# Will this change to a Trainium2 kernel pass its check?

The kernel runs 3 model parts in a row (commandr, nemotron, minicpmd) on the 8 cores of one Trainium2 chip. It is written with Tile and Bass and kept as a source tree under src/, which a build step joins into one file. The check builds it, runs it in the instruction-level simulator with the race detector on, and compares the outputs with a reference. The source before the change passes.

## The change

~~~diff
--- a/src/commandr/layer.py
+++ b/src/commandr/layer.py
@@ -86,8 +86,7 @@
         r.gather_rows(everyone, mine)
         filler.fill(4)
     k.stream.release(everyone.bitcast(BF)[0:1, 0:16])
-def last_piece(k, b):
+def last_buffers(b):
     i = NEXT_OWN % 2
-    with Round(k, [b.recv[i][:]], 1) as r:
-        r.scatter(b.recv[i][:], b.part[i][:])
+    return b.recv[i][:], b.part[i][:]
 
--- a/src/commandr/plan.py
+++ b/src/commandr/plan.py
@@ -49,6 +49,8 @@
         + [(f"c.{part}.wide", TT * P * 2, "start", "c.qkv") for part in ("cos", "sin")],
     ),
     **pack(LOW + 69, [("c.ynat", TT * OWN * P * 2, "c.sum", "n.write")]),
-    **pack(LOW + 45, [(f"c.all{t}", CORES * OWN * P * 2, "n.write", "n.write") for t in range(TT)]),
+    **pack(LOW + 12, [("c.all0", CORES * OWN * P * 2, "m.attn", "m.attn")]),
+    **pack(LOW + 22, [("c.all1", CORES * OWN * P * 2, "m.attn", "m.attn")]),
+    **pack(LOW + 33, [("c.all2", CORES * OWN * P * 2, "m.attn", "m.attn")]),
 }
 
--- a/src/commandr/write.py
+++ b/src/commandr/write.py
@@ -1,4 +1,4 @@
-from src.commandr.config import D, OWN, TT
+from src.commandr.config import OWN, TT
 from src.common import transpose
 from src.common.hw import BF, CORES, P
 def flips(k, b, banks):
@@ -12,11 +12,8 @@
         jobs.append((0.4, start, lambda tt=tt, box=box: k.nc.scalar.copy(out=b.ynat[:, tt, :, :], in_=box[0][:])))
     return jobs
 def pairs(k, b):
-    b.full = [k.arena.get(f"c.all{tt}", [P, CORES, OWN * P], BF) for tt in range(TT)]
-    return [(b.full[tt][:], b.ynat[:, tt, :, :].rearrange("p j d -> p (j d)")) for tt in range(TT)]
+    b.full = [k.arena.get(f"c.all{tt}", [P, OWN, CORES, P], BF) for tt in range(TT)]
+    return [(b.full[tt][:, j, :, :], b.ynat[:, tt, j, :]) for tt in range(TT) for j in range(OWN)]
 def save(k, b, out, tt):
-    rows = out[tt * P : (tt + 1) * P, :]
-    for j in range(OWN):
-        dst = rows[:, j * D // OWN : (j + 1) * D // OWN].rearrange("p (r d) -> p r d", d=P)
-        k.nc.sync.dma_start(out=dst, in_=b.full[tt][:, :, j * P : (j + 1) * P], cond=k.root)
+    k.nc.sync.dma_start(out=out[tt * P : (tt + 1) * P, :], in_=b.full[tt][:].rearrange("p j r d -> p (j r d)"), cond=k.root)
 
--- a/src/common/exchange.py
+++ b/src/common/exchange.py
@@ -3,12 +3,18 @@
     def __init__(self, k, outs, sends):
         self.k, self.used = k, 0
         self.guard = k.tc.collective(replica_groups=GROUP, shared_outs=list(outs), sems=sends)
-    def __enter__(self):
+    def open(self):
         self.cc = self.guard.__enter__()
         return self
+    def close(self):
+        assert self.used == len(self.cc.sems)
+        self.guard.__exit__(None, None, None)
+    def __enter__(self):
+        return self.open()
     def __exit__(self, *error):
-        assert error[0] or self.used == len(self.cc.sems)
-        return self.guard.__exit__(*error)
+        if error[0]:
+            return self.guard.__exit__(*error)
+        self.close()
     def _send(self, dst, src, held=False, **form):
         sem = self.cc.sems[self.used]
         self.used += 1
--- a/src/minicpmd/final.py
+++ b/src/minicpmd/final.py
@@ -3,17 +3,18 @@
 from src.common.hw import ALU, BF, CORES, P
 from src.minicpmd.config import B, D, KT
 SHARE = KT * B // CORES
-def reduce(k, b, send, bank, fill):
-    nc = k.nc
-    recv = k.arena.get("m.recv4", [P, CORES, SHARE], BF)
+def open_round(k, b):
+    b.recv4 = k.arena.get("m.recv4", [P, CORES, SHARE], BF)
+    b.sums = k.arena.get("m.sums", [P, CORES, SHARE], BF)
+    return Round(k, [b.recv4[:], b.sums[:]], 2).open()
+def reduce(k, b, r, send, bank, fill):
     mine = k.arena.get("m.mine", [P, SHARE], BF)
-    b.sums = k.arena.get("m.sums", [P, CORES, SHARE], BF)
-    with Round(k, [recv[:], b.sums[:]], 2) as r:
-        r.scatter(recv[:], send[:].rearrange("p (s f) -> p s f", s=CORES))
-        fill()
-        ps = handover.fold(k, bank, recv)
-        nc.vector.tensor_copy(out=mine[:], in_=ps[:])
-        r.gather(b.sums[:], mine[:])
+    r.scatter(b.recv4[:], send[:].rearrange("p (s f) -> p s f", s=CORES))
+    fill()
+    ps = handover.fold(k, bank, b.recv4)
+    k.nc.vector.tensor_copy(out=mine[:], in_=ps[:])
+    r.gather(b.sums[:], mine[:])
+    r.close()
 def store(k, b, x4, out, banks):
     nc = k.nc
     y = k.arena.get("m.y", [P, KT * B], BF)
--- a/src/minicpmd/layer.py
+++ b/src/minicpmd/layer.py
@@ -23,27 +23,30 @@
     k.nc.gpsimd.memset(b.qrot[:], 0.0)
 def attend(k, b, turn):
     x = b.x[:].rearrange("p j r b -> p (j r) b")[:, 0:KT, :]
+    b.recv = k.arena.get("m.recv", [P, CORES, SLOT], BF)
+    r = Round(k, [b.recv[:]], 1).open()
     h = norm(k, x, ("m.sq", "m.h", "m.rstd"), b.g_a, 4)
     k.stream.hold()
     kv = queries.project(k, b, h, (0, 1, 2, 3))
     b.send = k.arena.get("m.send", [P, CORES, SLOT], BF)
     queries.send(k, b, kv, (0, 1, 2, 3))
-    b.recv = k.arena.get("m.recv", [P, CORES, SLOT], BF)
-    with Round(k, [b.recv[:]], 1) as r:
-        r.scatter(b.recv[:], b.send[:])
+    r.scatter(b.recv[:], b.send[:])
+    r.close()
     k.stream.release(b.recv[0:1, 7, 0:16])
     turn(0)
     attention.run(k, b, ((0, 2), 4, 5, (6, 7)), turn)
 def finish(k, b, fills):
+    r = mix.open_round(k, b)
     ffn.prepare(k, b)
-    mix.values(k, b, 4)
+    mix.values(k, b, r, 4)
     fills[0]()
-    mix.project(k, b, 5, fills[1])
+    mix.project(k, b, r, 5, fills[1])
     x4 = b.x4[:].rearrange("p q (j b) -> p (q j) b", b=B)
     h = norm(k, x4, ("m.sq4", "m.h4", "m.rstd4"), b.g_m, 6)
+    r = final.open_round(k, b)
     ffn.hidden(k, b, h, (0, 1))
     send = k.arena.get("m.send4", [P, KT * B], BF)
     ffn.down(k, b, send[:], 2)
-    final.reduce(k, b, send, 4, fills[2])
+    final.reduce(k, b, r, send, 4, fills[2])
     final.store(k, b, x4, k.outs[2], (5, 6, 7))
 
--- a/src/minicpmd/mix.py
+++ b/src/minicpmd/mix.py
@@ -2,7 +2,11 @@
 from src.common.exchange import Round
 from src.common.hw import ALU, BF, CORES, F32, P
 from src.minicpmd.config import B, HEADS, LT, OK, OT, SEQ
-def values(k, b, bank):
+def open_round(k, b):
+    b.mixed = k.arena.get("m.recv2", [P, CORES, OK * SEQ], BF)
+    b.parts = k.arena.get("m.recv3", [P, CORES, OT * B], BF)
+    return Round(k, [b.mixed[:], b.parts[:]], 2).open()
+def values(k, b, r, bank):
     ps = k.arena.bank("mval", [P, HEADS // 2, 2, SEQ], F32, bank)
     w = [k.stream[f"m.uv.{c}"] for c in range(LT)]
     for hp in range(HEADS // 2):
@@ -12,10 +16,8 @@
     for i, rows in enumerate((slice(0, 64), slice(64, P))):
         src = ps[rows, :, i, :].unsqueeze(1).to_broadcast([64, CORES // 2, 2 * OK, SEQ])
         k.nc.vector.tensor_copy(out=send[rows, :, :, :], in_=src)
-    b.mixed = k.arena.get("m.recv2", [P, CORES, OK * SEQ], BF)
-    with Round(k, [b.mixed[:]], 1) as r:
-        r.scatter(b.mixed[:], send[:].rearrange("p a (h k) b -> p (a h) (k b)", h=2))
-def project(k, b, bank, fill):
+    r.scatter(b.mixed[:], send[:].rearrange("p a (h k) b -> p (a h) (k b)", h=2))
+def project(k, b, r, bank, fill):
     ps = k.arena.bank("mo", [P, OT, B], F32, bank)
     w = k.stream["m.o"]
     for j in range(OT):
@@ -23,9 +25,9 @@
     k.stream.free("m.o")
     send = k.arena.get("m.send3", [P, OT, B], BF)
     k.nc.vector.tensor_copy(out=send[:], in_=ps[:])
-    recv = k.arena.get("m.recv3", [P, CORES, OT * B], BF)
-    with Round(k, [recv[:]], 1) as r:
-        r.gather(recv[:], send[:].rearrange("p j b -> p (j b)"))
+    recv = b.parts
+    r.gather(recv[:], send[:].rearrange("p j b -> p (j b)"))
+    r.close()
     k.stream.release(recv[0:1, 7, 0:16])
     fill()
     b.x4 = k.arena.get("m.x4", [P, CORES // 2, OT * B], F32)
--- a/src/nemotron/layer.py
+++ b/src/nemotron/layer.py
@@ -48,25 +48,28 @@
     qkv.turn_values(k, b, 2)
     fill(2)
     attention.run(k, b, ((0, 2), (6, 7), 0), lambda: fill(4))
-def middle(k, b, norm, fill):
+def open_middle(k, b, norm, more):
     get = k.arena.get
     b.mixed = get("n.mixed", [P, CORES, HEADS, TOKENS], BF)
+    b.x1 = get("n.x1", [P, CORES, OWN * TOKENS], BF)
+    b.rows = norm.rows_buffers()
+    return Round(k, [b.mixed[:], b.x1[:], b.rows[1], more], 4).open()
+def middle(k, b, r, norm, fill):
+    get = k.arena.get
     b.own1 = get("n.own1", [P, OWN, TOKENS], F32)
     send = get("n.send", [P, OWN, TOKENS], BF)
-    b.x1 = get("n.x1", [P, CORES, OWN * TOKENS], BF)
-    mine, everyone = norm.rows_buffers()
-    with Round(k, [b.mixed[:], b.x1[:], everyone], 3) as r:
-        r.gather(b.mixed[:].rearrange("p r g t -> p r (g t)"), b.mixT[:].rearrange("p g t -> p (g t)"))
-        fill(3)
-        for j in range(OWN):
-            ps = mlp.project(k, b, j, j % 2)
-            k.nc.vector.tensor_tensor(out=b.own1[:, j, :], in0=ps[:], in1=b.own0[:, j, 0:TOKENS], op=ALU.add)
-            k.nc.scalar.copy(out=send[:, j, :], in_=b.own1[:, j, :])
-            norm.add(send[:, j, :])
-        r.gather(b.x1[:], send[:].rearrange("p j t -> p (j t)"))
-        norm.rows()
-        r.gather_rows(everyone, mine)
-        fill(3)
+    mine, everyone = b.rows
+    r.gather(b.mixed[:].rearrange("p r g t -> p r (g t)"), b.mixT[:].rearrange("p g t -> p (g t)"))
+    fill(3)
+    for j in range(OWN):
+        ps = mlp.project(k, b, j, j % 2)
+        k.nc.vector.tensor_tensor(out=b.own1[:, j, :], in0=ps[:], in1=b.own0[:, j, 0:TOKENS], op=ALU.add)
+        k.nc.scalar.copy(out=send[:, j, :], in_=b.own1[:, j, :])
+        norm.add(send[:, j, :])
+    r.gather(b.x1[:], send[:].rearrange("p j t -> p (j t)"))
+    norm.rows()
+    r.gather_rows(everyone, mine)
+    fill(3)
     k.stream.release(everyone.bitcast(BF)[0:1, 0:16])
 def feed(k, b, between):
     get = k.arena.get
@@ -77,16 +80,18 @@
     mlp.up(k, b, (0, 1, 2, 3, 4), between)
     k.stream.hold()
     mlp.down_first(k, b, (0, 1, 2))
-def hand_over(k, b, x_next, landing, first, fill):
-    recv = k.arena.get("n.recvA", [P, CORES, OWN * NEXT], BF)
+def open_hand_over(k, b, landing):
+    b.recvA = k.arena.get("n.recvA", [P, CORES, OWN * NEXT], BF)
+    return Round(k, [b.recvA[:], landing], 2).open()
+def hand_over(k, b, r, x_next, landing, first, fill):
     b.next = k.arena.get("n.next", [P, OWN, NEXT], BF)
-    with Round(k, [recv[:], landing], 2) as r:
-        r.scatter(recv[:], b.partA[:].rearrange("p s j t -> p s (j t)"))
-        first()
-        fill(4)
-        ps = handover.fold(k, 4, recv)
-        k.nc.vector.tensor_tensor(out=b.next[:], in0=ps[:].rearrange("p (j t) -> p j t", t=NEXT), in1=b.own1[:, :, 0:NEXT], op=ALU.add)
-        r.gather(landing, b.next[:].rearrange("p j t -> p (j t)"))
+    r.scatter(b.recvA[:], b.partA[:].rearrange("p s j t -> p s (j t)"))
+    first()
+    fill(4)
+    ps = handover.fold(k, 4, b.recvA)
+    k.nc.vector.tensor_tensor(out=b.next[:], in0=ps[:].rearrange("p (j t) -> p j t", t=NEXT), in1=b.own1[:, :, 0:NEXT], op=ALU.add)
+    r.gather(landing, b.next[:].rearrange("p j t -> p (j t)"))
+    r.close()
     fill(4)
     k.stream.release(landing[0:1, 7, 0:16])
     k.nc.vector.tensor_copy(out=x_next[:], in_=landing.rearrange("p r (j t) -> p j r t", t=NEXT))
--- a/src/nemotron/write.py
+++ b/src/nemotron/write.py
@@ -19,11 +19,10 @@
         ps = transpose.blocks(k, "nflip", bank, [b.yT[:, j, t * P : t * P + rows] for j in range(OWN)], rows)
         k.nc.scalar.copy(out=b.ynat[0:rows, t, :, :], in_=ps[:])
 def pairs(k, b):
-    b.full = [k.arena.get(f"n.out{t}", [P, CORES, OWN * P], BF) for t in range(TT)]
-    return [(b.full[t][:], b.ynat[:, t, :, :].rearrange("p j d -> p (j d)")) for t in range(TT)]
+    b.full = [k.arena.get(f"n.out{t}", [P, OWN, CORES, P], BF) for t in range(TT)]
+    return [(b.full[t][:, j, :, :], b.ynat[:, t, j, :]) for t in range(TT) for j in range(OWN)]
 def save(k, b, out, t):
     rows = min(P, TOKENS - t * P)
-    for j in range(OWN):
-        dst = out[t * P : t * P + rows, j * CORES * P : (j + 1) * CORES * P].rearrange("p (r d) -> p r d", d=P)
-        k.nc.sync.dma_start(out=dst, in_=b.full[t][0:rows, :, j * P : (j + 1) * P], cond=k.root)
+    src = b.full[t][0:rows, :, :, :].rearrange("p j r d -> p (j r d)")
+    k.nc.sync.dma_start(out=out[t * P : t * P + rows, :], in_=src, cond=k.root)
 
--- a/src/schedule.py
+++ b/src/schedule.py
@@ -69,11 +69,14 @@
         commandr.hand_over(k, c, n.x0, norm, filler)
         n.own0 = c.yT
         nemotron.normalize(k, n, n.x0[:].rearrange("p j r t -> p (j r) t"), norm, "a", 1, fill)
+        norm = nemotron.column_norm(k, 5)
+        recv, part = commandr.last_buffers(c)
+        r = nemotron.open_middle(k, n, norm, recv)
         nemotron.attend(k, n, fill)
         filler.drain()
-        commandr.last_piece(k, c)
-        norm = nemotron.column_norm(k, 2)
-        nemotron.middle(k, n, norm, fill)
+        nemotron.middle(k, n, r, norm, fill)
+        r.scatter(recv, part)
+        r.close()
         nemotron.normalize(k, n, n.x1[:].rearrange("p r (j t) -> p (r j) t", t=TOKENS), norm, "m", 3, fill)
         def last():
             commandr.add_up(k, c, 3, (6,))
@@ -83,15 +86,20 @@
             minicpmd.prepare(k, m)
             filler.add(queries.absorb_weights(k, m, 6))
             filler.add(n_mlp.down_rest(k, n, (6, 7)))
+        landing = k.arena.get("m.xin", [P, CORES, OWN * NEXT], BF)
+        r = nemotron.open_hand_over(k, n, landing[:])
         nemotron.feed(k, n, last)
         m.x = k.arena.get("m.x", [P, OWN, CORES, NEXT], BF)
-        landing = k.arena.get("m.xin", [P, CORES, OWN * NEXT], BF)
-        nemotron.hand_over(k, n, m.x, landing[:], save, fill)
+        nemotron.hand_over(k, n, r, m.x, landing[:], save, fill)
         fill(6)
         def turn_cache(s):
             if s == 0:
                 filler.drain()
                 n_write.scatter(k, n)
+                root.send(k, c_write.pairs(k, c))
+            if s == 3:
+                for tt in range(TT):
+                    c_write.save(k, c, outs[0], tt)
             if s < SEQ:
                 for job in cache.flips(k, s, (6, 7)):
                     job[1]()
@@ -101,10 +109,8 @@
             n_write.add(k, n, (6, 7))
             n_write.flip(k, n, 6)
         def to_root():
-            root.send(k, c_write.pairs(k, c) + n_write.pairs(k, n))
+            root.send(k, n_write.pairs(k, n))
         def saves():
-            for tt in range(TT):
-                c_write.save(k, c, outs[0], tt)
             for t in range(N_TT):
                 n_write.save(k, n, outs[1], t)
         minicpmd.finish(k, m, (turn_rest, to_root, saves))
~~~

## Review

The diff moves the tiles c.all0, c.all1 and c.all2 to new offsets in src/commandr/plan.py and opens rounds earlier in src/schedule.py. In which order do the rounds, the fillers and the sends run around the hunks?

~~~text
$ cat -n src/schedule.py | sed -n '30,109p'
30	def setup(tc, ins, outs, stack):
31	    k = SimpleNamespace(tc=tc, nc=tc.nc, ins=ins, outs=outs)
32	    k.arena = Arena(tc, stack, {**SHARED, **COMMANDR, **NEMOTRON, **MINICPMD})
33	    at, size, _, _ = k.arena.plan["ring"]
34	    k.stream = Stream(k, at, size)
35	    stack.enter_context(tc.manual_schedule())
36	    k.consts = Consts(k, (EPS, M_EPS))
37	    return k
38	def run(tc, ins, outs):
39	    with ExitStack() as stack:
40	        k = setup(tc, ins, outs, stack)
41	        filler = Filler()
42	        fill = filler.fill
43	        norms.tables(k)
44	        head = c_loads.start(k)
45	        c = commandr.start(k, head[:2])
46	        k.stream.push(head[2:])
47	        n, m = nemotron.constants(k), minicpmd.constants(k)
48	        c.angles.widen()
49	        k.consts.more()
50	        k.consts.crot = k.consts.selection("crot", P, rope.interleaved)
51	        k.stream.push(c_loads.ffn(k) + sum((c_loads.out(k, j) for j in range(C_OWN)), []))
52	        k.sync_pid = k.nc.sync.partition_id()
53	        k.root = k.sync_pid < 1
54	        k.stream.push(n_loads.qkv(k) + n_loads.proj(k) + n_loads.up(k) + n_loads.down(k))
55	        caches = [m_loads.cache(k, s) for s in range(SEQ)]
56	        k.stream.push(m_loads.queries(k) + caches[0] + caches[1] + m_loads.mix(k) + caches[2] + caches[3] + m_loads.ffn(k))
57	        k.pid = k.nc.gpsimd.partition_id()
58	        n.angles.widen()
59	        k.consts.nrot = k.consts.selection("nrot", P, rope.halves(32))
60	        m.turn = turn.make(k, m.tables)
61	        commandr.project(k, c)
62	        def constants():
63	            nemotron.turn_constants(k, n, 5)
64	            minicpmd.turn_constants(k, m, 4)
65	        commandr.feed(k, c, constants)
66	        norms.tables(k)
67	        n.x0 = k.arena.get("n.x0", [P, OWN, CORES, TOKENS], BF)
68	        norm = nemotron.column_norm(k, 0)
69	        commandr.hand_over(k, c, n.x0, norm, filler)
70	        n.own0 = c.yT
71	        nemotron.normalize(k, n, n.x0[:].rearrange("p j r t -> p (j r) t"), norm, "a", 1, fill)
72	        nemotron.attend(k, n, fill)
73	        filler.drain()
74	        commandr.last_piece(k, c)
75	        norm = nemotron.column_norm(k, 2)
76	        nemotron.middle(k, n, norm, fill)
77	        nemotron.normalize(k, n, n.x1[:].rearrange("p r (j t) -> p (r j) t", t=TOKENS), norm, "m", 3, fill)
78	        def last():
79	            commandr.add_up(k, c, 3, (6,))
80	            filler.add(c_write.flips(k, c, (5,)))
81	            filler.drain()
82	        def save():
83	            minicpmd.prepare(k, m)
84	            filler.add(queries.absorb_weights(k, m, 6))
85	            filler.add(n_mlp.down_rest(k, n, (6, 7)))
86	        nemotron.feed(k, n, last)
87	        m.x = k.arena.get("m.x", [P, OWN, CORES, NEXT], BF)
88	        landing = k.arena.get("m.xin", [P, CORES, OWN * NEXT], BF)
89	        nemotron.hand_over(k, n, m.x, landing[:], save, fill)
90	        fill(6)
91	        def turn_cache(s):
92	            if s == 0:
93	                filler.drain()
94	                n_write.scatter(k, n)
95	            if s < SEQ:
96	                for job in cache.flips(k, s, (6, 7)):
97	                    job[1]()
98	                    job[2]()
99	        minicpmd.attend(k, m, turn_cache)
100	        def turn_rest():
101	            n_write.add(k, n, (6, 7))
102	            n_write.flip(k, n, 6)
103	        def to_root():
104	            root.send(k, c_write.pairs(k, c) + n_write.pairs(k, n))
105	        def saves():
106	            for tt in range(TT):
107	                c_write.save(k, c, outs[0], tt)
108	            for t in range(N_TT):
109	                n_write.save(k, n, outs[1], t)
~~~

The diff opens rounds before the work that precedes their sends, through Round in src/common/exchange.py. How does that file take semaphores, hand out destinations and end a round?

~~~text
$ cat -n src/common/exchange.py | sed -n '1,70p'
1	from src.common.hw import GROUP
2	class Round:
3	    def __init__(self, k, outs, sends):
4	        self.k, self.used = k, 0
5	        self.guard = k.tc.collective(replica_groups=GROUP, shared_outs=list(outs), sems=sends)
6	    def __enter__(self):
7	        self.cc = self.guard.__enter__()
8	        return self
9	    def __exit__(self, *error):
10	        assert error[0] or self.used == len(self.cc.sems)
11	        return self.guard.__exit__(*error)
12	    def _send(self, dst, src, held=False, **form):
13	        sem = self.cc.sems[self.used]
14	        self.used += 1
15	        inc = self.cc.remote_dma_broadcast_einops(dst, src, remote_sem=sem, **form)
16	        if held:
17	            return lambda: self.cc.wait_inc(sem, inc, acquire=[dst], block_collective=True)
18	        self.cc.wait_inc(sem, inc, acquire=[dst])
19	    def gather(self, dst, src, held=False):
20	        return self._send(dst, src, held, repeat="R p f -> S p R f")
21	    def gather_rows(self, dst, src):
22	        return self._send(dst, src, repeat="R p f -> S (R p) f")
23	    def scatter(self, dst, src):
24	        return self._send(dst, src, rearrange="R p S f -> S p R f")
~~~

The diff gives c.all0, c.all1 and c.all2 new offsets with new life phases. Which tiles do the plans in src/ place, at which offsets and phases, and where is pack defined?

~~~text
$ grep -rnE 'pack\(|LOW =|LOW=|"m\.attn"|def pack' src
src/nemotron/plan.py:7:    **pack(CONST + 6.5, [("n.columns", 4 * KT * 4, "start", "end"), ("n.cos", TOKENS * 2, "start", "end"), ("n.sin", TOKENS * 2, "start", "end")]),
src/nemotron/plan.py:8:    **pack(
src/nemotron/plan.py:14:    **pack(LOW + 24, [("n.x0", WIDE, "c.out0", "n.norm1")]),
src/nemotron/plan.py:15:    **pack(
src/nemotron/plan.py:32:    **pack(LOW + 24, [("n.x1", WIDE, "n.proj", "n.norm2")]),
src/nemotron/plan.py:33:    **pack(LOW + 33, [("n.h", WIDE, "n.norm1", "n.qkv")]),
src/nemotron/plan.py:34:    **pack(LOW + 33, [("n.h2", WIDE, "n.norm2", "n.up")]),
src/nemotron/plan.py:35:    **pack(LOW + 33, [("n.partB", KT * LATE * 2, "n.down", "n.sum")]),
src/nemotron/plan.py:36:    **pack(LOW + 42, [("n.mixT", HEADS * TOKENS * 2, "n.norm1", "n.proj")]),
src/nemotron/plan.py:37:    **pack(LOW + 33, [("n.mixed", WIDE, "n.attn", "n.proj")]),
src/nemotron/plan.py:38:    **pack(
src/nemotron/plan.py:48:    **pack(
src/nemotron/plan.py:58:    **pack(LOW, [("n.send", ROWS * 2, "n.attn", "n.norm2"), ("n.own1", ROWS * 4, "n.attn", "n.sum")]),
src/nemotron/plan.py:59:    **pack(LOW + 4, [("n.recvB", KT * LATE * 2, "n.sum", "n.sum")]),
src/nemotron/plan.py:60:    **pack(LOW + 20, [("n.ynat", TT * OWN * P * 2, "n.sum", "n.write")]),
src/nemotron/plan.py:61:    **pack(LOW + 8, [(f"n.out{t}", CORES * OWN * P * 2, "n.write", "n.write") for t in range(TT)]),
src/commandr/plan.py:5:    **pack(
src/commandr/plan.py:14:    **pack(LOW, [("c.hT", KT * TOKENS * 2, "start", "c.ffn")]),
src/commandr/plan.py:15:    **pack(LOW, [(f"c.{name}{i}", CORES * TOKENS * 2, "c.out0", "c.sum") for name in ("part", "recv") for i in range(2)]),
src/commandr/plan.py:16:    **pack(
src/commandr/plan.py:35:    **pack(
src/commandr/plan.py:44:    **pack(LOW + 59.25, [("c.yT", OWN * TOKENS * 2, "c.out0", "c.write")]),
src/commandr/plan.py:45:    **pack(
src/commandr/plan.py:51:    **pack(LOW + 69, [("c.ynat", TT * OWN * P * 2, "c.sum", "n.write")]),
src/commandr/plan.py:52:    **pack(LOW + 45, [(f"c.all{t}", CORES * OWN * P * 2, "n.write", "n.write") for t in range(TT)]),
src/common/stages.py:21:    "m.attn",
src/common/plan.py:3:def pack(base, rows):
src/common/plan.py:9:SHARED = pack(
src/minicpmd/plan.py:5:    **pack(
src/minicpmd/plan.py:15:    **pack(LOW + 62.25, [("m.x", CORES * 96 * 2, "n.up", "m.mix"), ("m.recv", CORES * SLOT * 2, "n.up", "m.attn")]),
src/minicpmd/plan.py:16:    **pack(
src/minicpmd/plan.py:29:    **pack(LOW + 60.5, [("m.xin", CORES * 96 * 2, "n.down", "m.q")]),
src/minicpmd/plan.py:30:    **pack(LOW + 53.25, [("m.pT", SEQ * ST * HEADS * 2, "m.attn", "m.attn")]),
src/minicpmd/plan.py:31:    **pack(
src/minicpmd/plan.py:34:            ("m.pnew", SEQ * HEADS * 2, "n.down", "m.attn"),
src/minicpmd/plan.py:35:            ("m.top", SEQ * HEADS * 2, "n.down", "m.attn"),
src/minicpmd/plan.py:36:            ("m.max", SEQ * 4, "n.down", "m.attn"),
src/minicpmd/plan.py:37:            ("m.dg", SEQ * HEADS * 2, "n.down", "m.attn"),
src/minicpmd/plan.py:38:            ("m.rinv", 2 * HEADS * 4, "n.down", "m.attn"),
src/minicpmd/plan.py:42:    **pack(LOW + 65, [("m.qrot", 4 * SEQ * HEADS * 2, "n.down", "m.attn"), ("m.latrow", SEQ * LAT * 2, "n.down", "m.attn")]),
(42 lines in all)
~~~

The grep showed n.h and n.mixed both at LOW + 33, and n.x0 and n.x1 both at LOW + 24, with different phases; the schedule hunk opens n.mixed before attend. exchange.py waits per send and enters the collective once. Which sizes, offsets and phases do the nemotron tiles have?

~~~text
$ cat -n src/nemotron/plan.py | sed -n '1,64p'
1	from src.common.hw import CORES, P
2	from src.common.plan import CONST, LOW, pack
3	from src.nemotron.config import HEADS, KT, LATE, NEXT, OWN, TOKENS, TT, UT
4	ROWS = OWN * TOKENS
5	WIDE = KT * TOKENS * 2
6	BUFFERS = {
7	    **pack(CONST + 6.5, [("n.columns", 4 * KT * 4, "start", "end"), ("n.cos", TOKENS * 2, "start", "end"), ("n.sin", TOKENS * 2, "start", "end")]),
8	    **pack(
9	        LOW + 65,
10	        [("n.rows", P * 2, "start", "c.ffn")]
11	        + [(f"n.{part}.table", TT * 32 * 2, "start", "c.ffn") for part in ("cos", "sin")]
12	        + [(f"n.{part}.wide", TT * P * 2, "start", "c.ffn") for part in ("cos", "sin")],
13	    ),
14	    **pack(LOW + 24, [("n.x0", WIDE, "c.out0", "n.norm1")]),
15	    **pack(
16	        LOW + 24,
17	        [
18	            ("n.qraw", HEADS * TOKENS * 2, "c.out1", "n.attn"),
19	            ("n.kraw", TOKENS * 2, "c.out1", "n.attn"),
20	            ("n.qT", HEADS * TOKENS * 2, "c.out1", "n.attn"),
21	            ("n.kT", TOKENS * 2, "c.out1", "n.attn"),
22	            ("n.v", TT * P * 2, "c.out1", "n.attn"),
23	            ("n.pA", HEADS * P * 2, "c.out1", "n.attn"),
24	            ("n.pB", HEADS * TOKENS * 2, "c.out1", "n.attn"),
25	            ("n.pTA", HEADS * TOKENS * 2, "c.out1", "n.attn"),
26	            ("n.pTB", HEADS * 64 * 2, "c.out1", "n.attn"),
27	            ("n.vraw", TOKENS * 2, "c.out1", "n.attn"),
28	            ("n.soft", 64, "c.out1", "n.attn"),
29	            ("n.rtmp", 2 * TOKENS * 4, "c.out1", "n.attn"),
30	        ],
31	    ),
32	    **pack(LOW + 24, [("n.x1", WIDE, "n.proj", "n.norm2")]),
33	    **pack(LOW + 33, [("n.h", WIDE, "n.norm1", "n.qkv")]),
34	    **pack(LOW + 33, [("n.h2", WIDE, "n.norm2", "n.up")]),
35	    **pack(LOW + 33, [("n.partB", KT * LATE * 2, "n.down", "n.sum")]),
36	    **pack(LOW + 42, [("n.mixT", HEADS * TOKENS * 2, "n.norm1", "n.proj")]),
37	    **pack(LOW + 33, [("n.mixed", WIDE, "n.attn", "n.proj")]),
38	    **pack(
39	        LOW + 62.25,
40	        [
41	            ("n.sq", OWN * TOKENS * 4, "c.out0", "n.norm2"),
42	            ("n.mine", 2 * TOKENS * 4, "c.out0", "n.norm2"),
43	            ("n.all", 2 * TOKENS * 4, "c.out0", "n.norm2"),
44	            ("n.mean", TOKENS * 4, "c.out0", "n.norm2"),
45	            ("n.rstd", TOKENS * 4, "c.out0", "n.norm2"),
46	        ],
47	    ),
48	    **pack(
49	        LOW + 45,
50	        [
51	            ("n.hid", UT * TOKENS * 2, "n.up", "n.down"),
52	            ("n.partA", KT * NEXT * 2, "n.up", "n.hand"),
53	            ("n.recvA", KT * NEXT * 2, "n.up", "n.hand"),
54	            ("n.yT", ROWS * 2, "n.up", "m.mix"),
55	            ("n.next", OWN * NEXT * 2, "n.up", "n.hand"),
56	        ],
57	    ),
58	    **pack(LOW, [("n.send", ROWS * 2, "n.attn", "n.norm2"), ("n.own1", ROWS * 4, "n.attn", "n.sum")]),
59	    **pack(LOW + 4, [("n.recvB", KT * LATE * 2, "n.sum", "n.sum")]),
60	    **pack(LOW + 20, [("n.ynat", TT * OWN * P * 2, "n.sum", "n.write")]),
61	    **pack(LOW + 8, [(f"n.out{t}", CORES * OWN * P * 2, "n.write", "n.write") for t in range(TT)]),
62	}
~~~

The schedule lines 71 to 76 call normalize, attend and middle, and the hunk puts open_middle between normalize and attend. Which tiles does attend still take after that point?

~~~text
$ cat -n src/nemotron/layer.py | sed -n '1,60p'
1	from types import SimpleNamespace
2	from src.common import handover, norms, rope
3	from src.common.exchange import Round
4	from src.common.hw import ALU, BF, CORES, F32, P
5	from src.common.vectors import Vectors
6	from src.nemotron import attention, mlp, qkv
7	from src.nemotron.config import D, EPS, HEADS, KT, LATE, NEXT, ORDER, OWN, TOKENS, TT, UT
8	GROUPS = [slice(i, i + 3) for i in range(0, KT, 3)]
9	def spread(tile):
10	    return [tile[:, 0:32], tile[:, 32:64]]
11	def constants(k):
12	    b = SimpleNamespace()
13	    b.vectors = Vectors(k, "n", {v: k.ins[f"nemotron_{v}"] for v in ("g_a", "b_a", "g_m", "b_m")})
14	    b.angles = rope.Angles(k, "n", {n: k.ins[f"nemotron_{n}"] for n in ("cos", "sin")}, TOKENS, spread, (1.0, 0.0))
15	    return b
16	def turn_constants(k, b, bank):
17	    b.columns = b.vectors.turn(bank)
18	    b.cos, b.sin = b.angles.turn(bank)
19	def column_norm(k, bank):
20	    return norms.ColumnNorm(k, "n", OWN, TOKENS, bank)
21	def normalize(k, b, x, norm, which, bank, fill):
22	    b.h = k.arena.get({"a": "n.h", "m": "n.h2"}[which], [P, KT, TOKENS], BF)
23	    mean, rstd = (k.arena.get(f"n.{v}", [P, TOKENS], F32)[:] for v in ("mean", "rstd"))
24	    norm.finish(bank, mean, rstd, D, EPS)
25	    fill(2)
26	    order = range(KT) if which == "a" else ORDER
27	    norms.column_scale(k, x, b.h, mean, rstd, b.columns[f"g_{which}"], b.columns[f"b_{which}"], GROUPS, order)
28	def attend(k, b, fill):
29	    get = k.arena.get
30	    b.qraw = get("n.qraw", [P, HEADS, TOKENS], BF)
31	    b.kraw = get("n.kraw", [P, TOKENS], BF)
32	    b.qT = get("n.qT", [P, HEADS, TOKENS], BF)
33	    b.kT = get("n.kT", [P, TOKENS], BF)
34	    b.v = get("n.v", [P, TT, P], BF)
35	    b.vraw = get("n.vraw", [P, TOKENS], BF)
36	    b.pA = get("n.pA", [P, HEADS, P], BF)
37	    b.pB = get("n.pB", [P, HEADS, TOKENS], BF)
38	    b.pTA = get("n.pTA", [P, HEADS, TOKENS], BF)
39	    b.pTB = get("n.pTB", [P, HEADS, TOKENS - P], BF)
40	    b.rtmp = get("n.rtmp", [P, 2, TOKENS], F32)
41	    soft = get("n.soft", [P, 2, 2, HEADS], F32)
42	    b.soft = soft[:].rearrange("p u a h -> p u a h")
43	    b.mixT = get("n.mixT", [P, HEADS, TOKENS], BF)
44	    k.stream.hold()
45	    qkv.project(k, b, (0, 1, 2))
46	    fill(2)
47	    qkv.rotate(k, b, (3, 6, 7))
48	    qkv.turn_values(k, b, 2)
49	    fill(2)
50	    attention.run(k, b, ((0, 2), (6, 7), 0), lambda: fill(4))
51	def middle(k, b, norm, fill):
52	    get = k.arena.get
53	    b.mixed = get("n.mixed", [P, CORES, HEADS, TOKENS], BF)
54	    b.own1 = get("n.own1", [P, OWN, TOKENS], F32)
55	    send = get("n.send", [P, OWN, TOKENS], BF)
56	    b.x1 = get("n.x1", [P, CORES, OWN * TOKENS], BF)
57	    mine, everyone = norm.rows_buffers()
58	    with Round(k, [b.mixed[:], b.x1[:], everyone], 3) as r:
59	        r.gather(b.mixed[:].rearrange("p r g t -> p r (g t)"), b.mixT[:].rearrange("p g t -> p (g t)"))
60	        fill(3)
~~~

The schedule builds Arena from the plans and the hunks call k.arena.get earlier. How does the arena place a tile?

~~~text
$ grep -rnE . src/common/arena.py
1:from src.common.hw import BANK, KB, width
2:from src.common.stages import INDEX
3:SBUF_BYTES = 207 * KB
4:BANKS = 8
5:def check(plan):
6:    rows = sorted(plan.items(), key=lambda row: row[1][0])
7:    for i, (name, (at, size, first, last)) in enumerate(rows):
8:        assert at % 32 == 0 and 0 <= at and at + size <= SBUF_BYTES, (name, at, size)
9:        assert INDEX[first] <= INDEX[last], name
10:        for other, (at2, _, first2, last2) in rows[i + 1 :]:
11:            if at2 >= at + size:
12:                break
13:            apart = INDEX[last] < INDEX[first2] or INDEX[last2] < INDEX[first]
14:            assert apart, f"{name} and {other} share bytes while both live"
15:class Arena:
16:    def __init__(self, tc, stack, plan):
17:        check(plan)
18:        self.plan = plan
19:        self.taken = set()
20:        self.sbuf = stack.enter_context(tc.sbuf_pool(name="arena", bufs=1))
21:        self.psum = stack.enter_context(tc.psum_pool(name="banks", bufs=1))
22:        self.count = 0
23:    def unique(self, name):
24:        self.count += 1
25:        return f"{name.replace('.', '_')}_{self.count}"
26:    def get(self, name, shape, dtype, part=0):
27:        at, size, _, _ = self.plan[name]
28:        need = width(dtype)
29:        for n in shape[1:]:
30:            need *= n
31:        assert part + need <= size, (name, shape, part + need, size)
32:        return self.at(name, shape, dtype, at + part)
33:    def at(self, name, shape, dtype, offset):
34:        label = self.unique(name)
35:        return self.sbuf.tile(list(shape), dtype, name=label, tag=label, offset=offset)
36:    def bank(self, name, shape, dtype, bank):
37:        need = width(dtype)
38:        for n in shape[1:]:
39:            need *= n
40:        assert bank * BANK + need <= BANKS * BANK, (name, bank, need)
(42 lines in all)
~~~

The plan puts n.x1 and n.qraw at LOW + 24, n.h and n.mixed at LOW + 33; attend takes n.qraw and its kin after open_middle has taken n.x1. The arena does not fix an order of take and release. Where does the library decide how an overlapping tile waits?

~~~text
$ grep -rnE 'def (collective|tile|release|_release|manual_schedule|alloc|_alloc|sbuf_pool|tile_pool|wait_inc|_wait_release|__enter__|__exit__)|overlap|shared_outs|[Dd]eadlock' lib/concourse
(library or docs, not printed)
~~~

The schedule hunk takes n.x1 and n.mixed before attend, and exchange.py passes them as shared_outs. Where do the docs speak of shared outputs and overlapping offsets?

~~~text
$ grep -rnE 'shared_outs|[Oo]verlap|[Dd]eadlock|offset=|released|manual_schedule' docs
(library or docs, not printed)
~~~

The library grep named no deciding line. The docs grep pointed to docs/trainium-docs/programming-models/02-tile.md lines 29 to 62. There, from which event does an overlapping tile become live, and what happens when the earlier tile is still read or written?

~~~text
$ cat -n docs/trainium-docs/programming-models/02-tile.md | sed -n '44,120p'
(library or docs, not printed)
~~~

The hunk in src/schedule.py enters a collective with n.mixed and n.x1 as shared_outs before attend. What does 02-tile.md say that entering a collective does to the tiles in shared_outs?

~~~text
$ grep -rnE 'collective\(|shared_outs|block_collective|acquire=|peers|handshake' docs/trainium-docs/programming-models/02-tile.md
(library or docs, not printed)
~~~

02-tile.md lines 48 and 87 tell that a first write on shared bytes waits for the last use of the tiles written earlier, and that shared_outs lists tiles for the permitting signal. Where does the library handle shared_outs at the collective's entry?

~~~text
$ grep -rnE shared_outs lib/concourse
(library or docs, not printed)
~~~

The grep showed shared_outs handled in lib/concourse/tile.py, with the collective's body around lines 2329 to 2528 and shared_aps formed at line 2429. On those lines, is the ready signal traced at entry, and is it a write or a release of n.x1 and n.mixed?

~~~text
$ cat -n lib/concourse/tile.py | sed -n '2450,2529p'
(library or docs, not printed)
~~~

The lines showed a ready signal traced at entry with release=shared_aps (tile.py:2482-2487), usually its first step; they did not show if it counts as a write. n.x1 and n.qraw share LOW + 24, n.mixed and n.h share LOW + 33. Both scatters, the commandr buffers, the banks and the c.all bytes are still open. Does the early opening of the middle round stop the build?

## Verdict

1. The change opens the middle round, with n.mixed, n.x1 and the norm rows as shared outputs, before nemotron.attend instead of in middle (src/schedule.py hunk).
2. Before, middle took n.mixed and n.x1 after attend (src/nemotron/layer.py:51-58), so the ready signal followed the uses of n.qraw, n.kraw, n.qT, n.v and n.h.
3. Now the signal is traced first. lib/concourse/tile.py:2482-2487 gives it release=shared_aps, which likely makes it a use of n.x1 that claims its bytes.
4. n.x1 and n.qraw both begin at LOW + 24 (src/nemotron/plan.py:14-32). The plan separates them by phases, n.proj against c.out1 to n.attn, but check in src/common/arena.py compares only bytes and phases and does not see the call order.
5. 02-tile.md:48 makes a first write wait for the last use of tiles written earlier on its bytes. The first write of n.qraw in attend then waits for the last use of n.x1, after middle's gather. That gather needs n.mixT, and so attend and n.qraw. This is a cycle.
6. n.mixed and n.h share LOW + 33: the signal likely waits for the last read of n.h as well. Whether that adds to the cycle is open.
7. Open and weighed lower: the new c.all bytes, the later last_piece scatter, bank 5 of the norm, and the other early rounds. If the signal did not claim n.x1, a data race would be the alternative.

Forecast: deadlock.

## The check

~~~text
tile_stack_commandr_nemotron_minicpmd.py: 51 modules, 1973 lines
E   concourse.bass_interp.DeadlockException: Deadlock detected!
E   Tile n_vraw_257_2678 (needed by I-2810, InstTensorCopy from src/nemotron/qkv.py:21) is waiting for a slot of tag 'n_vraw_257' (without tag= or offset=, a tile's tag is its name) of pool 'arena' (bufs=1); live tiles on the bytes of that tag's free slots: n_x1_249_2668.
E   Tile n_kraw_253_2674 (needed by I-2809, InstTensorCopy from src/nemotron/qkv.py:20) is waiting for a slot of tag 'n_kraw_253' (without tag= or offset=, a tile's tag is its name) of pool 'arena' (bufs=1); live tiles on the bytes of that tag's free slots: n_x1_249_2668.
E   If tiles on the same bytes must be live at the same time, give one of them other bytes, for example with offset= or a larger ring window.
Core 0 deadlocked waiting for tile slot n_vraw_257_2678 (space=SB, bytes=49152, tag=Some("n_vraw_257_arena_95")) in I-2810
Core 0 deadlocked waiting for tile slot n_kraw_253_2674 (space=SB, bytes=49152, tag=Some("n_kraw_253_arena_95")) in I-2809
(cores stuck: [0]; every core's waits and its program are in check.log)
1 failed
~~~

## Finding the cause

The build stopped: n.vraw and n.kraw wait for a slot on bytes that n.x1 holds. Offset LOW + 24 is the meeting point. Which commandr tiles lie near, and with which phases?

~~~text
$ cat -n src/commandr/plan.py | sed -n '1,57p'
1	from src.commandr.config import FT, HEADS, KT, OWN, TOKENS, TT
2	from src.common.hw import CORES, P
3	from src.common.plan import CONST, LOW, pack
4	BUFFERS = {
5	    **pack(
6	        CONST + 2,
7	        [
8	            ("c.columns", KT * 4, "start", "end"),
9	            ("c.cos", TOKENS * 2, "start", "end"),
10	            ("c.sin", TOKENS * 2, "start", "end"),
11	            ("c.stats", 1024, "start", "c.qkv"),
12	        ],
13	    ),
14	    **pack(LOW, [("c.hT", KT * TOKENS * 2, "start", "c.ffn")]),
15	    **pack(LOW, [(f"c.{name}{i}", CORES * TOKENS * 2, "c.out0", "c.sum") for name in ("part", "recv") for i in range(2)]),
16	    **pack(
17	        LOW + 24,
18	        [
19	            ("c.qraw", HEADS * TOKENS * 2, "start", "c.attn"),
20	            ("c.kraw", TOKENS * 2, "start", "c.attn"),
21	            ("c.qT", HEADS * TOKENS * 2, "start", "c.attn"),
22	            ("c.kT", TOKENS * 2, "start", "c.attn"),
23	            ("c.v", TT * P * 2, "start", "c.attn"),
24	            ("c.p0", TOKENS * 2, "start", "c.attn"),
25	            ("c.p1", TOKENS * 2, "start", "c.attn"),
26	            ("c.pT0", TT * TOKENS * 2, "start", "c.attn"),
27	            ("c.pT1", TT * TOKENS * 2, "start", "c.attn"),
28	            ("c.soft", 96, "start", "c.attn"),
29	            ("c.rtmp", HEADS * P * 4, "start", "c.attn"),
30	            ("c.ktmp", P * 4, "start", "c.attn"),
31	            ("c.gate0", TOKENS * 4, "start", "c.ffn"),
32	            ("c.gate1", TOKENS * 4, "start", "c.ffn"),
33	        ],
34	    ),
35	    **pack(
36	        LOW + 45,
37	        [
38	            ("c.mixT", HEADS * TOKENS * 2, "start", "c.out1"),
39	            ("c.hidT", FT * TOKENS * 2, "start", "c.out1"),
40	            ("c.xcol", TT * OWN * P * 2, "start", "c.ffn"),
41	            ("c.xT", OWN * TOKENS * 2, "start", "c.sum"),
42	        ],
43	    ),
44	    **pack(LOW + 59.25, [("c.yT", OWN * TOKENS * 2, "c.out0", "c.write")]),
45	    **pack(
46	        LOW + 59.25,
47	        [("c.rows", P * 2, "start", "c.qkv")]
48	        + [(f"c.{part}.table", TT * 64 * 2, "start", "c.qkv") for part in ("cos", "sin")]
49	        + [(f"c.{part}.wide", TT * P * 2, "start", "c.qkv") for part in ("cos", "sin")],
50	    ),
51	    **pack(LOW + 69, [("c.ynat", TT * OWN * P * 2, "c.sum", "n.write")]),
52	    **pack(LOW + 12, [("c.all0", CORES * OWN * P * 2, "m.attn", "m.attn")]),
53	    **pack(LOW + 22, [("c.all1", CORES * OWN * P * 2, "m.attn", "m.attn")]),
54	    **pack(LOW + 33, [("c.all2", CORES * OWN * P * 2, "m.attn", "m.attn")]),
55	}
~~~

The plan names phases such as n.proj and c.sum. In which order do the stages stand, so that lifetimes can be compared with n.x1?

~~~text
$ cat -n src/common/stages.py | sed -n '1,40p'
1	ORDER = (
2	    "start",
3	    "c.qkv",
4	    "c.attn",
5	    "c.ffn",
6	    "c.out0",
7	    "n.norm1",
8	    "c.out1",
9	    "c.sum",
10	    "n.qkv",
11	    "n.attn",
12	    "n.proj",
13	    "c.write",
14	    "n.norm2",
15	    "n.up",
16	    "n.down",
17	    "n.hand",
18	    "m.cache",
19	    "m.q",
20	    "n.sum",
21	    "m.attn",
22	    "m.mix",
23	    "n.write",
24	    "m.ffn",
25	    "m.final",
26	    "end",
27	)
28	INDEX = {name: i for i, name in enumerate(ORDER)}
~~~

pack and LOW come from src/common/plan.py, as the import line of the plans shows. How do they round sizes, and where does the weight ring begin, which bounds the free bytes for n.x1?

~~~text
$ cat -n src/common/plan.py | sed -n '1,30p'
1	from src.common.hw import KB, P
2	CONST, LOW, RING, TOP = 0, 12, 84, 207
3	def pack(base, rows):
4	    out, at = {}, int(base * KB)
5	    for name, size, first, last in rows:
6	        out[name] = (at, size, first, last)
7	        at += -(-size // 32) * 32
8	    return out
9	SHARED = pack(
10	    CONST,
11	    [(f"k.{name}", 2 * P, "start", "end") for name in ("ident", "ones", "mask", "crot", "nrot", "mrot")]
12	    + [("k.columns", 32 * 4, "start", "end"), ("k.gate", 32, "start", "end")],
13	)
14	SHARED["k.ones32"] = (int(11.5 * KB), 4 * P, "start", "end")
15	SHARED["ring"] = (RING * KB, (TOP - RING) * KB, "start", "end")
~~~

The plans give sizes in terms of TOKENS, KT, OWN, HEADS and NEXT. What values do they have in nemotron and commandr, so that the bytes beside n.x1 can be counted?

~~~text
$ grep -rnE '^[A-Z_0-9, ]+ = ' src
src/nemotron/config.py:3:TOKENS = 192
src/nemotron/config.py:4:TT = 2
src/nemotron/config.py:5:D = 3072
src/nemotron/config.py:6:KT = D // P
src/nemotron/config.py:7:OWN = KT // CORES
src/nemotron/config.py:8:HEADS = 3
src/nemotron/config.py:9:UP = 9216 // CORES
src/nemotron/config.py:10:UT = UP // P
src/nemotron/config.py:11:EPS = 1e-5
src/nemotron/config.py:12:NEXT = 32
src/nemotron/config.py:13:LATE = TOKENS - NEXT
src/nemotron/config.py:14:ATTENTION = SimpleNamespace(HEADS=HEADS, TOKENS=TOKENS, SCALE=0.088388348)
src/nemotron/config.py:15:ORDER = [j * CORES + core for core in range(CORES) for j in range(OWN)]
src/nemotron/layer.py:8:GROUPS = [slice(i, i + 3) for i in range(0, KT, 3)]
src/nemotron/plan.py:4:ROWS = OWN * TOKENS
src/nemotron/plan.py:5:WIDE = KT * TOKENS * 2
src/nemotron/plan.py:6:BUFFERS = {
src/nemotron/attention.py:3:LAST = TOKENS - P
src/nemotron/loads.py:5:UP_COLS = 3 * P
src/nemotron/loads.py:6:OUT_COLS = 512
src/nemotron/qkv.py:4:HALF = KT // 2
src/commandr/norm.py:4:STEP = transpose.BLOCKS
src/commandr/config.py:3:NAME = "commandr"
src/commandr/config.py:4:TOKENS = 384
src/commandr/config.py:5:TT = TOKENS // P
src/commandr/config.py:6:D = 4096
src/commandr/config.py:7:KT = D // P
src/commandr/config.py:8:HEADS = 4
src/commandr/config.py:9:E = 128
src/commandr/config.py:10:FF = 7168 // CORES
src/commandr/config.py:11:FT = FF // P
src/commandr/config.py:12:NEXT = 192
src/commandr/config.py:13:OWN = 4
src/commandr/config.py:14:NEXT_OWN = 3
src/commandr/config.py:15:COLS = 512
src/commandr/config.py:16:EPS = 1e-5
src/commandr/config.py:17:SCALE = 0.088388348
src/commandr/config.py:18:ATTENTION = SimpleNamespace(HEADS=HEADS, TOKENS=TOKENS, SCALE=SCALE)
src/commandr/plan.py:4:BUFFERS = {
src/commandr/ffn.py:3:CHUNK = 16
(104 lines in all)
~~~

src/minicpmd/plan.py holds tiles too, some alive already at n.up. Which of its tiles are live between n.attn and n.norm2, and at which offsets?

~~~text
$ cat -n src/minicpmd/plan.py | sed -n '1,75p'
1	from src.common.hw import CORES, P
2	from src.common.plan import CONST, LOW, pack
3	from src.minicpmd.config import B, D, FT, HC, HEADS, KT, LAT, LT, OK, OT, SEQ, SLOT, ST
4	BUFFERS = {
5	    **pack(
6	        CONST + 9.5,
7	        [
8	            ("m.columns", (2 * KT + LT) * 4, "start", "end"),
9	            ("m.rows", P * 2, "start", "end"),
10	            ("m.turn", P * 2, "start", "end"),
11	            ("m.same", P * 2, "start", "end"),
12	            ("m.angle", 4 * 32, "start", "end"),
13	        ],
14	    ),
15	    **pack(LOW + 62.25, [("m.x", CORES * 96 * 2, "n.up", "m.mix"), ("m.recv", CORES * SLOT * 2, "n.up", "m.attn")]),
16	    **pack(
17	        LOW + 53.25,
18	        [
19	            ("m.sq", KT * B * 2, "n.down", "m.q"),
20	            ("m.h", KT * B * 2, "n.down", "m.q"),
21	            ("m.rstd", B * 4, "n.down", "m.q"),
22	            ("m.qsb", HC * B * 2, "n.down", "m.q"),
23	            ("m.kraw", B * 2, "n.down", "m.q"),
24	            ("m.ln", LT * B * 4, "n.down", "m.q"),
25	            ("m.ukT", LT * HC * P * 2, "n.down", "m.q"),
26	            ("m.send", CORES * SLOT * 2, "n.down", "m.q"),
27	        ],
28	    ),
29	    **pack(LOW + 60.5, [("m.xin", CORES * 96 * 2, "n.down", "m.q")]),
30	    **pack(LOW + 53.25, [("m.pT", SEQ * ST * HEADS * 2, "m.attn", "m.attn")]),
31	    **pack(
32	        LOW + 42,
33	        [
34	            ("m.pnew", SEQ * HEADS * 2, "n.down", "m.attn"),
35	            ("m.top", SEQ * HEADS * 2, "n.down", "m.attn"),
36	            ("m.max", SEQ * 4, "n.down", "m.attn"),
37	            ("m.dg", SEQ * HEADS * 2, "n.down", "m.attn"),
38	            ("m.rinv", 2 * HEADS * 4, "n.down", "m.attn"),
39	            ("m.ctx", LT * HEADS * SEQ * 2, "n.down", "m.mix"),
40	        ],
41	    ),
42	    **pack(LOW + 65, [("m.qrot", 4 * SEQ * HEADS * 2, "n.down", "m.attn"), ("m.latrow", SEQ * LAT * 2, "n.down", "m.attn")]),
43	    **pack(
44	        LOW + 22,
45	        [
46	            ("m.send2", CORES * OK * SEQ * 2, "m.mix", "m.mix"),
47	            ("m.recv2", CORES * OK * SEQ * 2, "m.mix", "m.mix"),
48	            ("m.send3", OT * B * 2, "m.mix", "m.mix"),
49	            ("m.recv3", CORES * OT * B * 2, "m.mix", "m.mix"),
50	            ("m.x4", KT * B * 4, "m.mix", "m.final"),
51	            ("m.sq4", KT * B * 2, "m.mix", "m.ffn"),
52	            ("m.h4", KT * B * 2, "m.mix", "m.ffn"),
53	            ("m.rstd4", B * 4, "m.mix", "m.ffn"),
54	            ("m.gate", FT * B * 4, "m.mix", "m.ffn"),
55	            ("m.hid", FT * B * 2, "m.mix", "m.ffn"),
56	        ],
57	    ),
58	    **pack(LOW + 33, [("m.send4", KT * B * 2, "m.ffn", "m.final"), ("m.recv4", KT * B * 2, "m.ffn", "m.final"), ("m.mine", KT * B * 2 // CORES, "m.ffn", "m.final"), ("m.sums", KT * B * 2, "m.ffn", "m.final"), ("m.y", KT * B * 2, "m.ffn", "m.final"), ("m.ynat", D * 2, "m.ffn", "m.final")]),
59	}
~~~

c.hidT and c.mixT end at c.out1, before n.qkv in stages.py, and LOW + 45 to 54 is then empty until n.hid. Moving n.x1 there depends on when c.out1 work runs. What does hand_over leave to the filler?

~~~text
$ cat -n src/commandr/layer.py | sed -n '40,93p'
40	    b.xcol = residual.load(k)
41	    chunks = ffn.steps(k, b, ((2, 3), (0, 1)))
42	    next(chunks)
43	    qkv.rotate(k, b, TT - 1, (4, 5))
44	    next(chunks)
45	    for _ in attention.steps(k, b):
46	        next(chunks)
47	    b.xT = k.arena.get("c.xT", [P, OWN, TOKENS], BF)
48	    residual.flip(k, b.xcol, b.xT, 4)
49	    between()
50	    for _ in chunks:
51	        pass
52	    buffers.make_out(k, b)
53	def add_up(k, b, j, banks):
54	    ps = handover.fold(k, banks[j % len(banks)], b.recv[j % 2], [b.xT[:, j, :]])
55	    k.nc.scalar.copy(out=b.yT[:, j, :], in_=ps[:])
56	def hand_over(k, b, x_next, norm, filler):
57	    pieces = [out.piece(k, b, j, (1, 2, 3)) for j in range(NEXT_OWN)]
58	    filler.add(out.piece(k, b, NEXT_OWN, (4, 5)))
59	    def finish(j, r):
60	        add_up(k, b, j, (6, 7))
61	        own = b.yT[:, j, 0:NEXT]
62	        wait = r.gather(x_next[:, j, :, :], own, held=j == 0)
63	        norm.add(own)
64	        return wait
65	    def run(jobs):
66	        for _, begin, end in jobs:
67	            begin()
68	            end()
69	    mine, everyone = norm.rows_buffers()
70	    scatter = lambda j: r.scatter(b.recv[j % 2][:], b.part[j % 2][:])
71	    with Round(k, [t[:] for t in b.recv] + [x_next[:], everyone], 7) as r:
72	        run(pieces[0])
73	        scatter(0)
74	        run(pieces[1])
75	        scatter(1)
76	        added = finish(0, r)
77	        run(pieces[2][:4])
78	        k.stream.hold()
79	        run(pieces[2][4:])
80	        added()
81	        scatter(2)
82	        finish(1, r)
83	        filler.fill(4)
84	        finish(2, r)
85	        norm.rows()
86	        r.gather_rows(everyone, mine)
87	        filler.fill(4)
88	    k.stream.release(everyone.bitcast(BF)[0:1, 0:16])
89	def last_buffers(b):
90	    i = NEXT_OWN % 2
91	    return b.recv[i][:], b.part[i][:]
~~~

An early ready signal stands on gpsimd and waits there for earlier users of its tiles. Which lines of src/ issue other work on gpsimd, and so could stand behind that signal during nemotron.attend?

~~~text
$ grep -rnE 'gpsimd|def (fill|drain|add|add_up|rows_buffers)\b|c\.(hidT|mixT|recv)|b\.hidT|b\.mixT|b\.recv\[|b\.part\[' src
src/nemotron/layer.py:43:    b.mixT = get("n.mixT", [P, HEADS, TOKENS], BF)
src/nemotron/layer.py:62:    r.gather(b.mixed[:].rearrange("p r g t -> p r (g t)"), b.mixT[:].rearrange("p g t -> p (g t)"))
src/nemotron/layer.py:98:    k.nc.gpsimd.tensor_copy(out=b.yT[:, :, 0:NEXT], in_=b.next[:])
src/nemotron/attention.py:52:            nc.scalar.copy(out=b.mixT[:, i : i + n, :], in_=m[:])
src/nemotron/attention.py:54:            nc.vector.tensor_copy(out=b.mixT[:, i : i + n, :], in_=m[:])
src/nemotron/write.py:9:def add(k, b, banks):
src/nemotron/write.py:16:    k.nc.gpsimd.memset(b.ynat[:, TT - 1, :, :], 0.0)
src/schedule.py:57:        k.pid = k.nc.gpsimd.partition_id()
src/commandr/layer.py:53:def add_up(k, b, j, banks):
src/commandr/layer.py:54:    ps = handover.fold(k, banks[j % len(banks)], b.recv[j % 2], [b.xT[:, j, :]])
src/commandr/layer.py:70:    scatter = lambda j: r.scatter(b.recv[j % 2][:], b.part[j % 2][:])
src/commandr/layer.py:91:    return b.recv[i][:], b.part[i][:]
src/commandr/plan.py:38:            ("c.mixT", HEADS * TOKENS * 2, "start", "c.out1"),
src/commandr/plan.py:39:            ("c.hidT", FT * TOKENS * 2, "start", "c.out1"),
src/commandr/attention.py:5:    return softmax.steps(k, ATTENTION, b.qT[:], b.kT[:], b.v, b.mixT, b.soft, b.p, b.pT, banks)
src/commandr/ffn.py:27:    nc.vector.scalar_tensor_tensor(out=b.hidT[:, m, :], in0=t, scalar=0.5, in1=up[:], op0=ALU.mult, op1=ALU.mult)
src/commandr/out.py:10:    pairs = [(w_o[:, g, o : o + P], b.mixT[:, g, :]) for g in range(HEADS)]
src/commandr/out.py:11:    return pairs + [(w_down[:, f, o : o + P], b.hidT[:, f, :]) for f in range(FT)]
src/commandr/out.py:14:    part = b.part[j % 2]
src/commandr/buffers.py:19:    b.mixT = get("c.mixT", [P, HEADS, TOKENS], BF)
src/commandr/buffers.py:20:    b.hidT = get("c.hidT", [P, FT, TOKENS], BF)
src/commandr/buffers.py:25:    b.recv = [get(f"c.recv{i}", [P, CORES, TOKENS], BF) for i in range(2)]
src/commandr/residual.py:9:        k.nc.gpsimd.dma_start(out=out[:, tt, :, :], in_=x[:, :, bass.ds(k.pid * P, P)])
src/common/filler.py:4:    def add(self, jobs):
src/common/filler.py:17:    def fill(self, us):
src/common/filler.py:20:    def drain(self):
src/common/stream.py:65:                self.k.nc.gpsimd.memset(load.clear(tile), 0.0)
src/common/consts.py:13:        self.k.nc.gpsimd.memset(self.ones[:], 1.0)
src/common/consts.py:15:        self.k.nc.gpsimd.memset(self.ones32[:], 1.0)
src/common/consts.py:21:            self.k.nc.gpsimd.memset(self.columns[value], value)
src/common/consts.py:27:        k.nc.gpsimd.memset(out[:], 0.0)
src/common/consts.py:29:            k.nc.gpsimd.affine_select(
src/common/consts.py:37:        k.nc.gpsimd.memset(out[:], 0.0)
src/common/consts.py:38:        k.nc.gpsimd.affine_select(
src/common/rope.py:25:                self.k.nc.gpsimd.memset(wide[:], fill)
src/common/rope.py:29:                    self.k.nc.gpsimd.tensor_copy(out=part, in_=table[0:rows, t, :])
src/common/norms.py:32:    def add(self, part):
src/common/norms.py:40:    def rows_buffers(self):
src/minicpmd/turn.py:22:    k.nc.gpsimd.tensor_tensor(out=shape(turn), in0=shape(same), in1=wide[0], op=ALU.mult)
src/minicpmd/turn.py:23:    k.nc.gpsimd.tensor_tensor(out=shape(swap), in0=shape(swap), in1=wide[1], op=ALU.mult)
(50 lines in all)
~~~

The filler runs commandr's last piece on banks 4 and 5; hand_over and normalize run a part of it, and the rest, with its reads of c.hidT, may come after the early open. The change makes ColumnNorm with bank 5 there. When does ColumnNorm first write its bank, before or after the filler's work?

~~~text
$ cat -n src/common/norms.py | sed -n '18,75p'
18	    for i, part in enumerate(parts):
19	        k.nc.tensor.matmul(out[:], lhsT=k.consts.ones[:], rhs=part, start=i == 0, stop=i == len(parts) - 1)
20	    return out
21	def tables(k):
22	    k.nc.scalar.preload_act_table_set("natural_log_exp_and_others")
23	def power(k, out, total, width, eps):
24	    n = total.shape[0]
25	    bias = k.consts.column(eps)[0:n, :]
26	    k.nc.scalar.activation(out=out, in_=total, func=ACT.Ln, scale=1.0 / width, bias=bias)
27	    k.nc.scalar.activation(out=out, in_=out, func=ACT.Exp, scale=-0.5)
28	class ColumnNorm:
29	    def __init__(self, k, name, tiles, n, bank):
30	        self.k, self.name, self.tiles, self.n, self.done = k, name, tiles, n, 0
31	        self.sums = k.arena.bank("sums", [P, 2, n], F32, bank)
32	    def add(self, part):
33	        k, i = self.k, self.done
34	        self.done += 1
35	        last = self.done == self.tiles
36	        sq = k.arena.get(f"{self.name}.sq", [P, self.n], F32, part=i * self.n * 4)
37	        k.nc.scalar.activation(out=sq[:], in_=part, func=ACT.Square)
38	        k.nc.tensor.matmul(self.sums[:, 0, :], lhsT=k.consts.ones[:], rhs=part, start=i == 0, stop=False, skip_group_check=True)
39	        k.nc.tensor.matmul(self.sums[:, 1, :], lhsT=k.consts.ones32[:], rhs=sq[:], start=False, stop=last, skip_group_check=True)
40	    def rows_buffers(self):
41	        self.mine = self.k.arena.get(f"{self.name}.mine", [1, 2, self.n], F32)
42	        self.all = self.k.arena.get(f"{self.name}.all", [CORES, 2 * self.n], F32)
43	        return self.mine[:].rearrange("p a n -> p (a n)"), self.all[:]
44	    def rows(self):
45	        self.k.nc.vector.tensor_copy(out=self.mine[:], in_=self.sums[0:1, :, :])
46	    def finish(self, bank, mean, rstd, width, eps):
47	        k, nc = self.k, self.k.nc
48	        total = k.arena.bank("stats", [P, 2, self.n], F32, bank)
49	        nc.tensor.matmul(total[:].rearrange("p a n -> p (a n)"), lhsT=k.consts.ones32[0:CORES, :], rhs=self.all[:], start=True, stop=True)
50	        nc.vector.tensor_scalar(out=mean, in0=total[:, 0, :], scalar1=1.0 / width, scalar2=None, op0=ALU.mult)
51	        nc.vector.tensor_tensor(out=rstd, in0=mean, in1=mean, op=ALU.mult)
52	        nc.vector.scalar_tensor_tensor(out=rstd, in0=total[:, 1, :], scalar=1.0 / width, in1=rstd, op0=ALU.mult, op1=ALU.subtract)
53	        power(k, rstd, rstd, 1, eps)
54	def column_scale(k, x, out, mean, rstd, gain, bias, groups, order):
55	    nc = k.nc
56	    n = x.shape[2]
57	    for g in groups:
58	        wide = [P, g.stop - g.start, n]
59	        nc.vector.tensor_tensor(out=out[:, g, :], in0=x[:, g, :], in1=mean.unsqueeze(1).to_broadcast(wide), op=ALU.subtract)
60	        nc.vector.tensor_tensor(out=out[:, g, :], in0=out[:, g, :], in1=rstd.unsqueeze(1).to_broadcast(wide), op=ALU.mult)
61	        for t in range(g.start, g.stop):
62	            part, by, plus = out[:, t, :], gain[:, order[t] : order[t] + 1], bias[:, order[t] : order[t] + 1]
63	            if t % 2:
64	                nc.scalar.activation(out=part, in_=part, func=ACT.Identity, scale=by, bias=plus)
65	            else:
66	                nc.vector.tensor_scalar(out=part, in0=part, scalar1=by, scalar2=plus, op0=ALU.mult, op1=ALU.add)
67	def column_rms_norm(k, x, work, out, rstd, gain, width, eps, bank):
68	    _, tiles, n = x.shape
69	    k.nc.scalar.activation(out=work, in_=x, func=ACT.Square)
70	    total = column_sum(k, "rms", bank, [work[:, t, :] for t in range(tiles)], n)
71	    power(k, rstd, total[:], width, eps)
72	    wide = [P, tiles, n]
73	    k.nc.vector.tensor_tensor(out=out, in0=x, in1=gain[:].unsqueeze(2).to_broadcast(wide), op=ALU.mult)
74	    k.nc.vector.tensor_tensor(out=out, in0=out, in1=rstd.unsqueeze(1).to_broadcast(wide), op=ALU.mult)
~~~

The grep showed one gpsimd memset in src/common/stream.py line 65 among work that may run during attend. Could a load that takes it stand behind the ready signal?

~~~text
$ cat -n src/common/stream.py | sed -n '20,95p'
20	    def __init__(self, k, base, size):
21	        self.k, self.base, self.size = k, base, size
22	        self.head = 0
23	        self.queue = []
24	        self.live = {}
25	        self.sems = [k.tc.alloc_semaphore(f"load{i}") for i in range(LANES)]
26	        self.small = [k.tc.alloc_semaphore(f"small{i}") for i in range(SMALL)]
27	        self.held = False
28	        self.gate = k.arena.get("k.gate", [1, 16], BF)
29	    def start(self, tile, out, source, sems=None):
30	        sems = sems or self.small
31	        sem = sems.pop(0)
32	        sems.append(sem)
33	        with self.k.tc.tile_critical(name="load", done={(sem, 16): [tile[:]]}):
34	            self.k.nc.sync.dma_start(out=out, in_=source, **cap(out)).then_inc(sem, 16)
35	    def push(self, loads):
36	        self.queue += loads
37	        self.pump()
38	    def free(self, *names):
39	        for name in names:
40	            del self.live[name]
41	        self.pump()
42	    def hold(self):
43	        self.held = True
44	    def release(self, arrival):
45	        self.held = False
46	        self.k.nc.sync.dma_start(out=self.gate[:], in_=arrival)
47	        self.pump()
48	    def room(self, nbytes):
49	        at = self.head if self.head + nbytes <= self.size else 0
50	        if any(at < end and first < at + nbytes for first, end, _ in self.live.values()):
51	            return None
52	        return at
53	    def pump(self):
54	        while self.queue and not self.held:
55	            load = self.queue[0]
56	            nbytes = -(-load.bytes // 32) * 32
57	            at = self.room(nbytes)
58	            if at is None:
59	                return
60	            self.queue.pop(0)
61	            self.head = at + nbytes
62	            tile = self.k.arena.at(load.name, load.shape, BF, self.base + at)
63	            self.live[load.name] = (at, at + nbytes, tile)
64	            if load.clear:
65	                self.k.nc.gpsimd.memset(load.clear(tile), 0.0)
66	            if load.source is not None:
67	                self.start(tile, load.store(tile) if load.store else tile[:], load.source, self.sems)
68	    def __getitem__(self, name):
69	        assert name in self.live, f"{name} is not loaded; the ring holds {sorted(self.live)}"
70	        return self.live[name][2]
71	def rows_by_partition(ap, first, last):
72	    return ap.rearrange("(p k) m -> p k m", p=P)[:, first:last, :]
73	def rows_by_tile(ap, first, last):
74	    return ap[first * P : last * P, :].rearrange("(k p) m -> p k m", p=P)
~~~

Norm bank 5 is first written by norm.add in middle, after the filler. Loads are held from attend's hold on, so no memset was seen there behind the signal. LOW + 45 to 54 has no plan tile from n.qkv to n.norm2. Does n.x1 there let the build order attend?

The message names n.vraw and n.kraw, needed by the copies in src/nemotron/qkv.py:20-21, as waiting on bytes that n.x1 holds. The hunk in src/schedule.py calls open_middle before attend, so the ready signal, with n.x1 in release, likely takes n.x1 at LOW + 24. n.x1 stays live until normalize reads it. The attend tiles from n.qraw on lie from LOW + 24 too (src/nemotron/plan.py:15-32), so their first writes wait for n.x1, whose gather waits for the attention made from them. The plan still says n.proj for n.x1, so check in src/common/arena.py saw no overlap. At LOW + 45, c.mixT and c.hidT end at c.out1, c.xcol ends at c.ffn, and n.hid begins at n.up; n.x1 needs 24 * 192 * 2 = 9216 bytes, to LOW + 54.

~~~diff
--- a/src/nemotron/plan.py
+++ b/src/nemotron/plan.py
@@ -29,7 +29,7 @@
             ("n.rtmp", 2 * TOKENS * 4, "c.out1", "n.attn"),
         ],
     ),
-    **pack(LOW + 24, [("n.x1", WIDE, "n.proj", "n.norm2")]),
+    **pack(LOW + 45, [("n.x1", WIDE, "n.qkv", "n.norm2")]),
     **pack(LOW + 33, [("n.h", WIDE, "n.norm1", "n.qkv")]),
     **pack(LOW + 33, [("n.h2", WIDE, "n.norm2", "n.up")]),
     **pack(LOW + 33, [("n.partB", KT * LATE * 2, "n.down", "n.sum")]),
~~~

The build likely orders attend, and the signal likely waits until the filler's last reads of c.mixT and c.hidT and until the last read of n.h. The check likely passes; a further slot cycle in a later early round is the main risk.

~~~text
tile_stack_commandr_nemotron_minicpmd.py: 51 modules, 1973 lines
Relative error of output 0 in the simulator: 4.578e-03
Relative error of output 1 in the simulator: 8.292e-03
Relative error of output 2 in the simulator: 8.822e-03
1 passed
~~~

## Why

The schedule hunk opens the middle round, with n.x1 among its shared outputs, before nemotron.attend. In src/nemotron/plan.py, n.x1 and the pack from n.qraw on both began at LOW + 24. Tile's scheduler stopped the build: n_vraw and n_kraw, needed at src/nemotron/qkv.py:20-21, waited for slots on bytes where n_x1 was live, while the gather into n.x1 comes after attend. Moving n.x1 to LOW + 45, with its plan phase widened and the early opening kept, passed. The runs do not separate the ready signal from other effects of the early round.

In these runs, the build failed where the round naming n.x1 was opened before attend on bytes of tiles that attend writes, and held where it was opened after attend or n.x1 lay off those bytes.

Read before the verdict: src/schedule.py:30-109, src/common/exchange.py:1-70, src/nemotron/plan.py:1-64, src/nemotron/layer.py:1-60, docs/trainium-docs/programming-models/02-tile.md:44-120, lib/concourse/tile.py:2450-2529.
